# Will this change to a Trainium2 kernel pass its check?

The kernel runs 3 model parts in a row (w2v, aftf, olmo1) on the 8 cores of one Trainium2 chip. It is written with Tile and Bass and kept as a source tree under src/, which a build step joins into one file. The check builds it, runs it in the instruction-level simulator with the race detector on, and compares the outputs with a reference. The source before the change passes.

## The change

~~~diff
--- a/src/common/mlp.py
+++ b/src/common/mlp.py
@@ -44,16 +44,16 @@
             s.last(e, out, a.pair[3])
             banks.give(e.tick(copy(out[:, r0 : r0 + nr, T * (j % 4) : T * (j % 4) + T], ps.rearrange("p (s t) -> p s t", t=T))))
             yield
-def run(K, p, ups=(), downs=(), beside=None, loads=()):
+def run(K, p, ups=(), downs=(), beside=None, loads=(), each=1):
     a = K.A
     with section(K, f"mlp_{p.hid}_{len(ups)}{len(downs)}") as s:
         banks = Banks(K, s)
         if beside:
             beside.into(s, (4,))
-        for other, steps in ((None, up(K, s, p, banks, ups)), (beside, down(K, s, p, banks, downs))):
+        for steps in (up(K, s, p, banks, ups), down(K, s, p, banks, downs)):
             for _ in steps:
                 if banks.i == 1:
                     K.stream.put(K, s, loads, (s.pe, 1))
-                if other:
-                    other.step()
+                for _ in range(each if beside else 0):
+                    beside.step()
 
--- a/src/olmo1/enter.py
+++ b/src/olmo1/enter.py
@@ -1,6 +1,5 @@
 from src.common import norms
 from src.common.section import section
-from src.common.types import ALU
 from src.olmo1.config import EPS
 def run(K, y):
     nc, a = K.nc, K.A
@@ -13,7 +12,7 @@
         s.last(s.pool, a["power"])
 def columns(K):
     nc, a = K.nc, K.A
-    z, z3, vec = a["zg2"], a["z3_s"], a["vec3"]
+    z, z3 = a["zg2"], a["z3_s"]
     x = z[0:32, :].rearrange("p (f k) -> p f k", k=8)
     with section(K, "columns_olmo1") as s:
         for half, clock in enumerate((s.dve, s.act)):
@@ -21,13 +20,9 @@
             for k in range(4):
                 step = nc.tensor.transpose(ps[:, 32 * k : 32 * k + 32], x[:, :, 4 * half + k], a["ident"][0:32, 0:32])
             clock.wait(s.pe.tick(step))
-            for k in range(8):
-                c, src = 8 * (k // 4) + 4 * half + k % 4, ps[:, 32 * (k % 4) : 32 * (k % 4) + 32]
-                if half:
-                    step = nc.scalar.mul(z3[:, c, :], src, vec[:, c : c + 1])
-                else:
-                    step = nc.vector.tensor_scalar(out=z3[:, c, :], in0=src, scalar1=vec[:, c : c + 1], scalar2=None, op0=ALU.mult)
-            s.free(clock.tick(step), z3, a.pair[2], vec)
+            copy = (nc.vector.tensor_copy, nc.scalar.copy)[half]
+            step = copy(z3[:, 4 * half : 4 * half + 4, :], ps[:, 0:128].rearrange("p (k t) -> p k t", k=4))
+            s.free(clock.tick(step), z3, a.pair[2])
         for h in range(2):
             step = nc.vector.tensor_copy(a["y2c"][:, 4 * h : 4 * h + 4, :].rearrange("p s n -> p (s n)"), a["y2"][0:32, :])
         s.dve.tick(step)
--- /dev/null
+++ b/src/olmo1/fold.py
@@ -0,0 +1,22 @@
+from src.common.types import ACTF, ALU
+class Fold:
+    def __init__(self, K, c):
+        self.K, self.c, self.i, self.added = K, c, 0, []
+        self.todo = [(w, k) for w in ("up", "gate") for k in range(8)]
+    def into(self, s, _):
+        self.s, self.added = s, []
+    def step(self):
+        if self.i == len(self.todo):
+            return
+        (w, k), a, s = self.todo[self.i], self.K.A, self.s
+        low, high, g, t = a[f"{w}{self.c}0"], a[f"{w}{self.c}1"], a["vec3"], a[f"ft{self.c}{self.i % 2}"]
+        nc = self.K.nc
+        s.act.wait(*self.added[-2:-1])
+        done = s.act.tick(nc.scalar.activation(out=t[:, :], in_=high[:, k, :], func=ACTF.Copy, scale=g[:, 8 + k : 9 + k]))
+        s.dve.wait(done)
+        step = nc.vector.scalar_tensor_tensor(out=low[:, k, :], in0=low[:, k, :], scalar=g[:, k : k + 1], in1=t[:, :], op0=ALU.mult, op1=ALU.add)
+        self.added.append(s.dve.tick(step))
+        s.last(s.act, high, g, t)
+        s.last(s.dve, low, g, t)
+        self.i += 1
+
--- a/src/olmo1/gateup.py
+++ b/src/olmo1/gateup.py
@@ -8,11 +8,11 @@
         for j in range(2):
             ps, sg = a.pair[(2 * q + j) % 4], a[f"sg{j}"]
             for i, w in enumerate(("gate", "up")):
-                for c in range(16):
-                    piece = a[f"{w}{half}{c // 8}"]
-                    lhsT = piece[:, c % 8, :].rearrange("p (m j) -> p m j", j=4)[:, :, 2 * (q % 2) + j]
+                for c in range(8):
+                    piece = a[f"{w}{half}0"]
+                    lhsT = piece[:, c, :].rearrange("p (m j) -> p m j", j=4)[:, :, 2 * (q % 2) + j]
                     s.last(s.pe, piece)
-                    step = nc.tensor.matmul(ps[:, i, 0:256], lhsT=lhsT, rhs=z[:, :, 32 * c : 32 * c + 32], start=c == 0, stop=c == 15)
+                    step = nc.tensor.matmul(ps[:, i, 0:256], lhsT=lhsT, rhs=z[:, :, 32 * c : 32 * c + 32], start=c == 0, stop=c == 7)
                 full = s.pe.tick(step)
                 if s.pe.n == 1:
                     K.stream.put(K, s, loads, full)
--- a/src/olmo1/plan.py
+++ b/src/olmo1/plan.py
@@ -6,8 +6,10 @@
 PLAN = {
     **{n: (o * KB, (128, 8, 512), BF16, SINCE.get(n, 2), 15 if o < 16 else 16) for n, o in AT.items()},
     **{n: (o * KB, (128, 4, 4, 256), BF16, since, 17) for n, (o, since) in DOWN.items()},
-    "z3_s": (67 * KB, (128, 16, 32), BF16, 15, 16),
-    "z3_d": (135 * KB, (128, 8, 512), BF16, 11, 16),
+    **{f"ft0{i}": ((16 + 2 * i) * KB, (128, 512), F32, 6, 6) for i in range(2)},
+    **{f"ft1{i}": ((62 + 2 * i) * KB, (128, 512), F32, 12, 15) for i in range(2)},
+    "z3_s": (67 * KB, (128, 8, 32), BF16, 15, 16),
+    "z3_d": (135 * KB, (128, 8, 256), BF16, 11, 16),
     "sel": (44 * KB, (32, 224), BF16, 14, 17),
     "sel_f": (45 * KB, (32, 224), F32, 14, 14),
     "y2c": (102 * KB, (32, 8, 256), BF16, 15, 16),
--- a/src/schedule.py
+++ b/src/schedule.py
@@ -6,6 +6,7 @@
 from src.common.context import Kernel
 from src.olmo1 import down, gateup
 from src.olmo1 import enter as olmo1_enter
+from src.olmo1 import fold as olmo1_fold
 from src.olmo1 import load as olmo1_load
 from src.olmo1 import plan as olmo1_plan
 from src.w2v import attend, load, qkv
@@ -46,22 +47,24 @@
         both = attend.Attend(K, (w2v.A, w2v.B))
         attend.steps(K, both, 12)
         scatter(K, "mixA_d", "mixA_s")
+        olmo1_load.cast(K)
         attend.steps(K, both, 4)
         project.matmuls(K, A)
         project.norm(K, A)
         project.columns(K, A)
         gather(K, "hA_d", "hA_s")
+        load_(K, "olmo1_0", olmo1_load.gate_up(K, "gate00", "gate01", "up00", "up01"))
         attend.steps(K, both, 4)
-        mlp.run(K, A, range(4), loads=olmo1_load.gate_up(K, "gate00", "gate01", "up00", "up01"))
-        mlp.run(K, A, downs=range(4))
+        fold = olmo1_fold.Fold(K, 0)
+        mlp.run(K, A, range(4), beside=fold, each=2)
+        mlp.run(K, A, downs=range(4), beside=fold)
         scatter(K, "pA_d0", "pA_s0")
-        mlp.run(K, A, downs=range(4, 8))
+        mlp.run(K, A, downs=range(4, 8), beside=fold)
         pA = scatter(K, "pA_d1", "pA_s1", later=True)
         attend.steps(K, both, 5)
         pA()
         scatter(K, "mixB_d", "mixB_s")
         aftf_load.cast(K)
-        olmo1_load.cast(K)
     with exchange.round_of(K, 6, "x1_d", "hB_d", "mix2_d", "h2_d0", "h2_d1", "y0_root"):
         finish.run(K, A, ("stg2", 0))
         enter.run(K, a["yA"])
@@ -75,39 +78,41 @@
         warm.run(K, 40)
         mix.run(K, aftf_load.late(K))
         scatter(K, "mix2_d", "mix2_s")
-        mlp.run(K, B, range(3))
+        mlp.run(K, B, (0, 1), loads=olmo1_load.gate_up(K, "up10"))
         project.matmuls(K, P)
         project.norm(K, P)
-        mlp.run(K, B, (3,))
+        mlp.run(K, B, (2,))
         for p in (C, D):
             project.columns(K, p)
             gather(K, p.hd, p.h)
         stores.send_stripes(K, a["y0_root"], w2v.A.stripes, a["yA"])
-        mlp.run(K, B, downs=(0, 1, 2, 3))
-    with exchange.round_of(K, 3, "p2_0_d0", "p2_0_d1", "z3_d"):
-        mlp.run(K, C, range(4), range(4), loads=olmo1_load.gate_up(K, "gate10", "up10", "up11") + olmo1_load.down(K, "dn00", "dn01"))
+        mlp.run(K, B, (3,), (0, 1))
+    with exchange.round_of(K, 5, "p2_0_d0", "p2_0_d1", "z3_d", "pB_d0", "pB_d1"):
+        mlp.run(K, C, range(4), range(4), loads=olmo1_load.gate_up(K, "gate10", "up11"))
         scatter(K, "p2_0_d0", "p2_0_s0")
         mlp.run(K, C, downs=range(4, 8))
         scatter(K, "p2_0_d1", "p2_0_s1")
-        mlp.run(K, D, range(4))
+        mlp.run(K, B, downs=(2, 3, 4))
         finish.run(K, C, ("stg2", 2))
         olmo1_enter.run(K, a["y2"])
-        mlp.run(K, B, downs=(4, 5))
+        mlp.run(K, B, downs=(5, 6))
         olmo1_enter.columns(K)
         z3 = gather(K, "z3_d", "z3_s", later=True)
-        mlp.run(K, B, downs=(6, 7))
-        mlp.run(K, D, downs=range(8))
+        mlp.run(K, B, downs=(7,))
+        fold = olmo1_fold.Fold(K, 1)
+        mlp.run(K, D, range(4), beside=fold, loads=olmo1_load.gate_up(K, "gate11"))
         z3()
-        load_(K, "olmo1_late", olmo1_load.gate_up(K, "gate11") + olmo1_load.down(K, "dn10"))
-    with exchange.round_of(K, 7, "hid3_d0", "hid3_d1", "pB_d0", "pB_d1", "p2_1_d0", "p2_1_d1", "res3"):
-        gateup.quarter(K, 0)
-        gather(K, "hid3_d0", "hid3_s0")
         scatter(K, "pB_d0", "pB_s0")
         scatter(K, "pB_d1", "pB_s1")
-        gateup.quarter(K, 1, olmo1_load.down(K, "dn11"))
+    with exchange.round_of(K, 5, "hid3_d0", "hid3_d1", "p2_1_d0", "p2_1_d1", "res3"):
+        gateup.quarter(K, 0, olmo1_load.down(K, "dn00", "dn01", "dn11"))
+        gather(K, "hid3_d0", "hid3_s0")
+        gateup.quarter(K, 1)
         gather(K, "hid3_d1", "hid3_s1")
+        mlp.run(K, D, downs=range(8), beside=fold, each=2)
         scatter(K, "p2_1_d0", "p2_1_s0")
         scatter(K, "p2_1_d1", "p2_1_s1")
+        load_(K, "olmo1_late", olmo1_load.down(K, "dn10"))
         scatter(K, "res3", "y2c")
         down.selector(K)
     with exchange.round_of(K, 6, "hid3_d2", "hid3_d3", "y0_root", "y1_root", "y2_root0", "y2_root1"):
~~~

## Review

The diff adds tiles ft00 to ft11 and resizes z3_s and z3_d in src/olmo1/plan.py, so placement is the first thing to settle. This call reads that plan file: at which offsets and for which phases do the weights, z3_s, z3_d and the new ft tiles live?

~~~text
$ cat -n src/olmo1/plan.py | sed -n '1,60p'
1	from src.common.types import BF16, F32
2	KB = 1024
3	AT = {"gate00": 0, "gate01": 8, "up00": 46, "up01": 54, "gate10": 86, "gate11": 94, "up10": 16, "up11": 114}
4	SINCE = {"gate10": 10, "gate11": 12, "up10": 11, "up11": 13}
5	DOWN = {"dn00": (70, 13), "dn01": (78, 13), "dn10": (26, 15), "dn11": (165, 16)}
6	PLAN = {
7	    **{n: (o * KB, (128, 8, 512), BF16, SINCE.get(n, 2), 15 if o < 16 else 16) for n, o in AT.items()},
8	    **{n: (o * KB, (128, 4, 4, 256), BF16, since, 17) for n, (o, since) in DOWN.items()},
9	    "z3_s": (67 * KB, (128, 16, 32), BF16, 15, 16),
10	    "z3_d": (135 * KB, (128, 8, 512), BF16, 11, 16),
11	    "sel": (44 * KB, (32, 224), BF16, 14, 17),
12	    "sel_f": (45 * KB, (32, 224), F32, 14, 14),
13	    "y2c": (102 * KB, (32, 8, 256), BF16, 15, 16),
14	    "res3": (122 * KB, (32, 8, 256), BF16, 15, 17),
15	    **{f"hid3_s{q}": ((62 + q) * KB, (128, 2, 256), BF16, 16, 17) for q in range(4)},
16	    **{f"hid3_d{q}": ((127, 156, 0, 8)[q] * KB, (128, 8, 512), BF16, 16, 17) for q in range(4)},
17	    "sg0": (193 * KB, (128, 256), F32, 16, 16),
18	    "sg1": (194 * KB, (128, 256), F32, 16, 16),
19	    **{f"y3_{i}": (66 * KB + 512 * i, (128, 256), BF16, 17, 17) for i in range(2)},
20	    "vec3": (197 * KB + 320, (128, 16), F32, 0, 15),
21	    "vec3_b": (197 * KB + 384, (128, 16), BF16, 0, 5),
22	}
~~~

The change puts ft00 and ft01 at 16 and 18 KB for phase 6, and ft10 and ft11 at 62 and 64 KB for phases 12 to 15, while vec3 ends at phase 15. The phase numbers need the schedule named in the diff. This call reads src/schedule.py: in which order do the sections run and what else is loaded?

~~~text
$ cat -n src/schedule.py | sed -n '1,80p'
1	from src.aftf import enter, mix, near
2	from src.aftf import groups as aftf_groups
3	from src.aftf import load as aftf_load
4	from src.aftf import plan as aftf_plan
5	from src.common import arena, consts, exchange, finish, mlp, project, stores, warm
6	from src.common.context import Kernel
7	from src.olmo1 import down, gateup
8	from src.olmo1 import enter as olmo1_enter
9	from src.olmo1 import load as olmo1_load
10	from src.olmo1 import plan as olmo1_plan
11	from src.w2v import attend, load, qkv
12	from src.w2v import enter as w2v_enter
13	from src.w2v import config as w2v
14	from src.w2v import plan as w2v_plan
15	from src.w2v.groups import GROUP
16	PLAN = {**consts.PLAN, **w2v_plan.PLAN, **aftf_plan.PLAN, **olmo1_plan.PLAN}
17	def run(tc, ins, outs):
18	    nc = tc.nc
19	    with nc.sbuf_tensor("arena", [128, arena.SIZE // 4], arena.F32) as slab:
20	        K = Kernel(tc, ins, outs, arena.Arena(nc, slab, PLAN))
21	        with tc.manual_schedule():
22	            stages(K)
23	def stages(K):
24	    a, load_ = K.A, K.stream.issue
25	    A, B, (C, D), P = GROUP["A"], GROUP["B"], aftf_groups.STRIPES, aftf_groups.PROJECT
26	    load_(K, "first", load.first(K))
27	    K.read_rank()
28	    load.norm_vectors(K)
29	    consts.make(K)
30	    load_(K, "heads", load.entered(K) + load.heads(K) + aftf_load.positions(K) + load.kept(K))
31	    load.other_vectors(K)
32	    with exchange.round_of(K, 6, "h0_1", "mixA_d", "mixB_d", "hA_d", "pA_d0", "pA_d1"):
33	        load.cast(K, 0, 16)
34	        w2v_enter.run(K)
35	        gather(K, "h0_1", "h0_s")
36	        load.biases(K)
37	        load.cast(K, 16, 39)
38	        near.weigh(K)
39	        qkv.run(K, 0)
40	        near.flip(K)
41	        load.residual(K)
42	        qkv.run(K, 1, load.second(K) + aftf_load.early(K))
43	        aftf_load.vectors(K)
44	        olmo1_load.vectors(K)
45	        aftf_load.biases(K)
46	        both = attend.Attend(K, (w2v.A, w2v.B))
47	        attend.steps(K, both, 12)
48	        scatter(K, "mixA_d", "mixA_s")
49	        attend.steps(K, both, 4)
50	        project.matmuls(K, A)
51	        project.norm(K, A)
52	        project.columns(K, A)
53	        gather(K, "hA_d", "hA_s")
54	        attend.steps(K, both, 4)
55	        mlp.run(K, A, range(4), loads=olmo1_load.gate_up(K, "gate00", "gate01", "up00", "up01"))
56	        mlp.run(K, A, downs=range(4))
57	        scatter(K, "pA_d0", "pA_s0")
58	        mlp.run(K, A, downs=range(4, 8))
59	        pA = scatter(K, "pA_d1", "pA_s1", later=True)
60	        attend.steps(K, both, 5)
61	        pA()
62	        scatter(K, "mixB_d", "mixB_s")
63	        aftf_load.cast(K)
64	        olmo1_load.cast(K)
65	    with exchange.round_of(K, 6, "x1_d", "hB_d", "mix2_d", "h2_d0", "h2_d1", "y0_root"):
66	        finish.run(K, A, ("stg2", 0))
67	        enter.run(K, a["yA"])
68	        project.matmuls(K, B)
69	        project.columns(K, aftf_groups.ENTER)
70	        x1 = gather(K, "x1_d", "x1_s", later=True)
71	        project.norm(K, B)
72	        project.columns(K, B)
73	        x1()
74	        gather(K, "hB_d", "hB_s")
75	        warm.run(K, 40)
76	        mix.run(K, aftf_load.late(K))
77	        scatter(K, "mix2_d", "mix2_s")
78	        mlp.run(K, B, range(3))
79	        project.matmuls(K, P)
80	        project.norm(K, P)
~~~

The plan gave spans in phase numbers, and the diff's third schedule hunk reaches past line 80. This call reads the rest of src/schedule.py: which sections and exchange rounds follow, and what surrounds the moved mlp and gateup sections?

~~~text
$ cat -n src/schedule.py | sed -n '81,150p'
81	        mlp.run(K, B, (3,))
82	        for p in (C, D):
83	            project.columns(K, p)
84	            gather(K, p.hd, p.h)
85	        stores.send_stripes(K, a["y0_root"], w2v.A.stripes, a["yA"])
86	        mlp.run(K, B, downs=(0, 1, 2, 3))
87	    with exchange.round_of(K, 3, "p2_0_d0", "p2_0_d1", "z3_d"):
88	        mlp.run(K, C, range(4), range(4), loads=olmo1_load.gate_up(K, "gate10", "up10", "up11") + olmo1_load.down(K, "dn00", "dn01"))
89	        scatter(K, "p2_0_d0", "p2_0_s0")
90	        mlp.run(K, C, downs=range(4, 8))
91	        scatter(K, "p2_0_d1", "p2_0_s1")
92	        mlp.run(K, D, range(4))
93	        finish.run(K, C, ("stg2", 2))
94	        olmo1_enter.run(K, a["y2"])
95	        mlp.run(K, B, downs=(4, 5))
96	        olmo1_enter.columns(K)
97	        z3 = gather(K, "z3_d", "z3_s", later=True)
98	        mlp.run(K, B, downs=(6, 7))
99	        mlp.run(K, D, downs=range(8))
100	        z3()
101	        load_(K, "olmo1_late", olmo1_load.gate_up(K, "gate11") + olmo1_load.down(K, "dn10"))
102	    with exchange.round_of(K, 7, "hid3_d0", "hid3_d1", "pB_d0", "pB_d1", "p2_1_d0", "p2_1_d1", "res3"):
103	        gateup.quarter(K, 0)
104	        gather(K, "hid3_d0", "hid3_s0")
105	        scatter(K, "pB_d0", "pB_s0")
106	        scatter(K, "pB_d1", "pB_s1")
107	        gateup.quarter(K, 1, olmo1_load.down(K, "dn11"))
108	        gather(K, "hid3_d1", "hid3_s1")
109	        scatter(K, "p2_1_d0", "p2_1_s0")
110	        scatter(K, "p2_1_d1", "p2_1_s1")
111	        scatter(K, "res3", "y2c")
112	        down.selector(K)
113	    with exchange.round_of(K, 6, "hid3_d2", "hid3_d3", "y0_root", "y1_root", "y2_root0", "y2_root1"):
114	        for q in (2, 3):
115	            gateup.quarter(K, q)
116	            gather(K, f"hid3_d{q}", f"hid3_s{q}")
117	        finish.run(K, B)
118	        finish.run(K, D)
119	        stores.send_stripes(K, a["y0_root"], w2v.B.stripes, a["yB"])
120	        stores.send_stripes(K, a["y1_root"], ((0, 1), (256, 1)), a["y2"])
121	        stores.store(K, 0, a["y0_root"])
122	        stores.store(K, 1, a["y1_root"])
123	        for i in range(2):
124	            down.run(K, i)
125	            stores.send_columns(K, a[f"y2_root{i}"], a[f"y3_{i}"])
126	    for i in range(2):
127	        stores.store(K, 2, a[f"y2_root{i}"], 128 * i)
128	def gather(K, dst, src, later=False):
129	    return exchange.gather(K, K.A[dst][:, :, :], K.A[src][:, :, :], later)
130	def scatter(K, dst, src, later=False):
131	    return exchange.scatter(K, K.A[dst][:, :, :], K.A[src][:, :, :], later)
~~~

The schedule lines show sections in order but not what phase number each one gets. The diff lets mlp.run step the Fold in up and down loops. This call reads src/common/mlp.py: how many steps do up and down yield, and which tiles, banks and waits do they use?

~~~text
$ cat -n src/common/mlp.py | sed -n '1,60p'
1	from src.common.section import section
2	from src.common.types import ACTF
3	def chunks(T):
4	    n = 8 if 8 * T <= 512 else 4
5	    return [(r, n) for r in range(0, 8, n)]
6	class Banks:
7	    def __init__(self, K, s):
8	        self.K, self.s, self.i, self.emptied = K, s, 0, []
9	    def take(self, n):
10	        self.s.pe.wait(*self.emptied[-2:-1] if self.i > 1 else ())
11	        self.i += 1
12	        return self.K.A.bank(6 + (self.i - 1) % 2)[:, 0:n]
13	    def give(self, mark):
14	        self.emptied.append(mark)
15	        return mark
16	def up(K, s, p, banks, tiles):
17	    nc, a, T = K.nc, K.A, p.T
18	    h, w, hid = a[p.hd], a[p.wup], a[p.hid]
19	    for j in tiles:
20	        for r0, nr in chunks(T):
21	            ps = banks.take(nr * T)
22	            for k in range(8):
23	                cols = h[:, r0 : r0 + nr, T * k : T * k + T]
24	                mm = nc.tensor.matmul(ps, lhsT=w[:, k, 128 * j : 128 * j + 128], rhs=cols, start=k == 0, stop=k == 7)
25	            s.act.wait(s.pe.tick(mm))
26	            b, out = a[p.vec][:, p.bup + j : p.bup + j + 1], hid[:, j, r0 * T : r0 * T + nr * T]
27	            s.last(s.pe, h, w)
28	            s.last(s.act, hid, a[p.vec], a.pair[3])
29	            banks.give(s.act.tick(nc.scalar.activation(out=out, in_=ps, func=ACTF.Gelu_apprx_tanh, bias=b)))
30	            yield
31	def down(K, s, p, banks, tiles):
32	    nc, a, T = K.nc, K.A, p.T
33	    w, hid = a[p.wdn], a[p.hid]
34	    s.pe.wait(*banks.emptied[-1:])
35	    for j in tiles:
36	        for r0, nr in chunks(T):
37	            ps = banks.take(nr * T)
38	            for k in range(4):
39	                mm = nc.tensor.matmul(ps, lhsT=w[:, k, 128 * j : 128 * j + 128], rhs=hid[:, k, r0 * T : r0 * T + nr * T], start=k == 0, stop=k == 3)
40	            e, copy = ((s.dve, nc.vector.tensor_copy), (s.act, nc.scalar.copy))[banks.i % 2]
41	            e.wait(s.pe.tick(mm))
42	            out = a[f"{p.ps}{j // 4}"]
43	            s.last(s.pe, w, hid)
44	            s.last(e, out, a.pair[3])
45	            banks.give(e.tick(copy(out[:, r0 : r0 + nr, T * (j % 4) : T * (j % 4) + T], ps.rearrange("p (s t) -> p s t", t=T))))
46	            yield
47	def run(K, p, ups=(), downs=(), beside=None, loads=()):
48	    a = K.A
49	    with section(K, f"mlp_{p.hid}_{len(ups)}{len(downs)}") as s:
50	        banks = Banks(K, s)
51	        if beside:
52	            beside.into(s, (4,))
53	        for other, steps in ((None, up(K, s, p, banks, ups)), (beside, down(K, s, p, banks, downs))):
54	            for _ in steps:
55	                if banks.i == 1:
56	                    K.stream.put(K, s, loads, (s.pe, 1))
57	                if other:
58	                    other.step()
~~~

The schedule builds the arena from src/common/arena.py and the PLAN spans, and the diff adds spans to it. This call reads src/common/arena.py: how is a tile's byte range guarded against its predecessors, and are the phase numbers used at run time or only checked?

~~~text
$ cat -n src/common/arena.py | sed -n '1,80p'
1	from src.common.types import BF16, F32
2	SIZE = 207 * 1024
3	PAIRS = 4
4	def width(shape, dtype):
5	    n = 4 if dtype == F32 else 2
6	    for d in shape[1:]:
7	        n *= d
8	    return n
9	def check(plan):
10	    rows = [(o, o + width(s, t), a, b, n) for n, (o, s, t, a, b) in plan.items()]
11	    for i, (lo, hi, a, b, n) in enumerate(rows):
12	        assert hi <= SIZE and lo % 32 == 0, f"{n} ends at {hi}"
13	        for lo2, hi2, a2, b2, n2 in rows[:i]:
14	            assert hi <= lo2 or hi2 <= lo or b < a2 or b2 < a, f"{n} and {n2} share bytes in stages {max(a, a2)}..{min(b, b2)}"
15	class Arena:
16	    def __init__(self, nc, slab, plan):
17	        check(plan)
18	        base = nc.lookup_mloc(slab).addr
19	        self.t = {n: nc.alloc_sbuf_tensor_at(n, list(s), t, offset=base + o) for n, (o, s, t, _, _) in plan.items()}
20	        for name, shape in (("y0_root", [1280, 1024]), ("y1_root", [512, 1024]), ("y2_root0", [128, 2048]), ("y2_root1", [128, 2048])):
21	            self.t[name] = nc.dram_tensor(name, shape, BF16)
22	        self.pair = [nc.alloc_psum_tensor(f"pair{i}", [128, 2, 512], F32) for i in range(PAIRS)]
23	    def __getitem__(self, name):
24	        return self.t[name]
25	    def bank(self, i):
26	        return self.pair[i // 2][:, i % 2, :]
27	    def half(self, i):
28	        return self.pair[i // 2][:, i % 2, :].bitcast(BF16)
~~~

The Fold calls s.last, s.act.wait, s.dve.wait and tick from src/common/section.py, named in the imports of the diff. This call reads that file: what do last, free, wait and tick register, and what does a section wait for on entry and exit?

~~~text
$ cat -n src/common/section.py | sed -n '1,80p'
1	from contextlib import contextmanager
2	ENGINES = ("tensor", "scalar", "vector", "gpsimd")
3	def whole(t):
4	    return t[tuple(slice(None) for _ in t.shape)]
5	class Clock:
6	    def __init__(self, section, engine, sem):
7	        self.section, self.engine, self.sem, self.n, self.seen = section, engine, sem, 0, {}
8	    def tick(self, step):
9	        step.then_inc(self.sem, 1)
10	        self.n += 1
11	        return self, self.n
12	    def wait(self, *marks):
13	        for clock, n in marks:
14	            if clock.section is self.section and self.seen.get(clock, 0) < n:
15	                self.seen[clock] = n
16	                self.engine.wait_ge(clock.sem, n)
17	class Section:
18	    def __init__(self, nc, sems, done):
19	        self.done, self.at_end, self.loads = done, {}, {}
20	        self.sp = Clock(self, nc.sync, None)
21	        self.clocks = [Clock(self, getattr(nc, e), sem) for e, sem in zip(ENGINES, sems)]
22	        self.pe, self.act, self.dve, self.pool = self.clocks
23	    def free(self, mark, *tensors):
24	        self.done.setdefault((mark[0].sem, mark[1]), []).extend(map(whole, tensors))
25	    def last(self, clock, *tensors):
26	        for t in tensors:
27	            self.at_end[clock, t.name] = t
28	    def close(self):
29	        for (clock, _), t in self.at_end.items():
30	            self.free((clock, clock.n), t)
31	        for c in self.clocks:
32	            if c.n:
33	                self.done.setdefault((c.sem, c.n), [])
34	@contextmanager
35	def section(K, name):
36	    done = {}
37	    with K.nc.named_scope(name), K.tc.tile_critical(name=name, done=done):
38	        s = Section(K.nc, K.sems, done)
39	        yield s
40	        s.close()
~~~

Sections register releases by tile, and the arena only asserts declared stages, so stage numbers order nothing at run time. Open hazards from the diff: D downs now run after dn11 loads and hid3_d0 arrives; ft00, ft01 and up10 share the bytes from 16 to 20 KB; vec3 ends at 15; counts move between rounds. This call reads the merged src/aftf/plan.py: where do D's hidden tile, down weights and partials lie?

~~~text
$ cat -n src/aftf/plan.py | sed -n '1,60p'
1	from src.common.types import BF16, F32
2	KB = 1024
3	PLAN = {
4	    "pos": (42 * KB, (128, 4, 512), BF16, 0, 9),
5	    "nearT": (156 * KB + 256, (128, 1280), BF16, 0, 10),
6	    "wq2": (22 * KB, (128, 8, 128), BF16, 0, 10),
7	    "wk2": (24 * KB, (128, 8, 128), BF16, 0, 10),
8	    "wv2": (20 * KB, (128, 8, 128), BF16, 0, 10),
9	    "wup2": (26 * KB, (128, 8, 512), BF16, 0, 14),
10	    "wdn2": (34 * KB, (128, 4, 1024), BF16, 0, 14),
11	    "wo2": (70 * KB, (128, 8, 1024), BF16, 8, 12),
12	    "x1_s": (123 * KB + 512, (128, 8, 64), BF16, 8, 10),
13	    "x1_d": (135 * KB, (128, 8, 512), BF16, 7, 10),
14	    "heT": (62 * KB, (128, 512), BF16, 10, 10),
15	    "hvT": (63 * KB, (128, 512), BF16, 10, 10),
16	    "sig": (64 * KB, (128, 512), BF16, 10, 10),
17	    "heN": (65 * KB, (128, 4, 128), BF16, 10, 10),
18	    "hvN": (66 * KB, (128, 4, 128), BF16, 10, 10),
19	    "rden": (114 * KB, (128, 512), F32, 10, 10),
20	    "mix2_s": (119 * KB, (128, 8, 64), BF16, 10, 12),
21	    "mix2_d": (120 * KB, (128, 8, 64), BF16, 10, 12),
22	    "xC": (110 * KB, (64, 1024), F32, 8, 15),
23	    "zg2": (205 * KB, (64, 1024), BF16, 8, 15),
24	    **{f"h2_s{h}": (124 * KB + 512 + 512 * h, (128, 8, 32), BF16, 12, 14) for h in range(2)},
25	    **{f"h2_d{h}": ((127 + 4 * h) * KB, (128, 8, 256), BF16, 10, 14) for h in range(2)},
26	    **{f"hid2_{h}": ((155 + 2 * h) * KB, (128, 4, 256), BF16, 14, 14) for h in range(2)},
27	    **{f"p2_{h}_s{j}": ((165 + 8 * h + 2 * j) * KB, (128, 8, 128), BF16, 14, 15) for h in range(2) for j in range(2)},
28	    **{f"p2_{h}_d{j}": ((169 + 8 * h + 2 * j) * KB, (128, 8, 128), BF16, 10, 15) for h in range(2) for j in range(2)},
29	    "y2": (42 * KB, (64, 1024), BF16, 15, 17),
30	    "bo2": (199 * KB, (64, 1024), BF16, 5, 8),
31	    "bd2": (201 * KB, (64, 1024), BF16, 5, 15),
32	    "vec2": (197 * KB + 160, (128, 40), F32, 0, 15),
33	    "vec2_b": (198 * KB, (128, 40), BF16, 0, 7),
34	    "stg2": (197 * KB + 512, (128, 3, 16), F32, 4, 15),
35	    "negmax": (198 * KB + 512, (128, 8), F32, 0, 10),
36	    "bkrow": (198 * KB + 128, (1, 128), BF16, 0, 10),
37	}
~~~

The aftf plan puts hid2_0 and hid2_1 at 155 and 157 KB, 2 KB each, and line 16 of the olmo1 plan puts hid3_d1 at 156 KB, 8 KB wide, so hid3_d1 covers hid2_1. The schedule names exchange.round_of and exchange.gather. This call reads src/common/exchange.py: what orders an arrival in hid3_d1 against reads on the receiving core?

~~~text
$ cat -n src/common/exchange.py | sed -n '1,80p'
1	from contextlib import contextmanager
2	from concourse import mybir
3	from concourse.replica_groups import get_cc_xor_peer_info
4	from src.common.section import whole
5	from src.common.types import CORES, GROUPS
6	@contextmanager
7	def round_of(K, transfers, *filled):
8	    outs = [whole(K.A[n]) for n in filled]
9	    with K.tc.collective(replica_groups=GROUPS, shared_outs=outs, sems=transfers) as cc:
10	        K.round = (cc, iter(cc.sems))
11	        yield
12	        assert next(K.round[1], None) is None, "the round has transfers left"
13	def send(K, dst, src, later, **how):
14	    cc, sems = K.round
15	    arrived = next(sems)
16	    with K.nc.named_scope("send_" + src.tensor.name):
17	        inc = cc.remote_dma_broadcast_einops(dst, src, remote_sem=arrived, **how)
18	        if later:
19	            return lambda: cc.wait_inc(arrived, inc, acquire=[dst], block_collective=True)
20	        cc.wait_inc(arrived, inc, acquire=[dst])
21	def gather(K, dst, src, later=False):
22	    flat = src if len(src.shape) == 2 else src.rearrange("p k t -> p (k t)")
23	    return send(K, dst, flat, later, repeat="R p c -> S p R c")
24	def scatter(K, dst, src, later=False):
25	    return send(K, dst, src, later, rearrange="R p S c -> S p R c")
26	def to_root(K, dst, parts):
27	    cc, sems = K.round
28	    arrived = next(sems)
29	    for place, src in parts(0):
30	        K.nc.gpsimd.dma_start(out=place, in_=src)
31	    for arm in K.tc.SwitchCoreId([mybir.EngineType.Pool], n=128):
32	        rank = arm.logical % CORES
33	        if rank:
34	            peer = get_cc_xor_peer_info(arm.logical, rank)
35	            for place, src in parts(rank):
36	                cc.remote_dma(place, src, remote_sem=arrived, pid=peer.peer_pid, routing_id=peer.peer_routing_id, dma_engine_mask=peer.peer_dma_mask)
37	        else:
38	            masks = [get_cc_xor_peer_info(arm.logical + r, r).peer_dma_mask for r in range(1, CORES)]
39	            cc.wait_entry_barrier(synchronizes=[whole(dst)])
40	            cc.wait_inc(arrived, len(parts(0)) * sum(m.bit_count() for m in masks), acquire=[whole(dst)])
~~~

The D group's tile names are needed, since the schedule takes C and D from aftf_groups.STRIPES and the plan gives only hid2_0 and hid2_1. This call searches src/ for hid2_, for the pB partials, and for the group fields: which hidden tile does D read in its downs, and where is pB_d placed?

~~~text
$ grep -rnE 'hid2_|"hidB|pB_|p\{|hid3_d|STRIPES|pA_|wdn2|"hid"|hidA' src
src/olmo1/down.py:15:            hid, c = a[f"hid3_d{j // 2}"], 256 * (j % 2) + 128 * i
src/olmo1/gateup.py:7:    with section(K, f"gateup{q}") as s:
src/olmo1/plan.py:16:    **{f"hid3_d{q}": ((127, 156, 0, 8)[q] * KB, (128, 8, 512), BF16, 16, 17) for q in range(4)},
src/schedule.py:25:    A, B, (C, D), P = GROUP["A"], GROUP["B"], aftf_groups.STRIPES, aftf_groups.PROJECT
src/schedule.py:32:    with exchange.round_of(K, 6, "h0_1", "mixA_d", "mixB_d", "hA_d", "pA_d0", "pA_d1"):
src/schedule.py:57:        scatter(K, "pA_d0", "pA_s0")
src/schedule.py:59:        pA = scatter(K, "pA_d1", "pA_s1", later=True)
src/schedule.py:102:    with exchange.round_of(K, 7, "hid3_d0", "hid3_d1", "pB_d0", "pB_d1", "p2_1_d0", "p2_1_d1", "res3"):
src/schedule.py:104:        gather(K, "hid3_d0", "hid3_s0")
src/schedule.py:105:        scatter(K, "pB_d0", "pB_s0")
src/schedule.py:106:        scatter(K, "pB_d1", "pB_s1")
src/schedule.py:108:        gather(K, "hid3_d1", "hid3_s1")
src/schedule.py:113:    with exchange.round_of(K, 6, "hid3_d2", "hid3_d3", "y0_root", "y1_root", "y2_root0", "y2_root1"):
src/schedule.py:116:            gather(K, f"hid3_d{q}", f"hid3_s{q}")
src/aftf/config.py:1:D, HID, TOKENS, STRIPES, MINE = 1024, 4096, 512, 2, 64
src/aftf/groups.py:7:        T=32, at=32 * h, z="zg2", h=f"h2_s{h}", vec="vec2", gain=GM, bias=BM, banks=((4, 5), (0, 2))[h], hd=f"h2_d{h}", wup="wup2", hid=f"hid2_{h}", bup=BUP,
src/aftf/groups.py:8:        wdn="wdn2", ps=f"p2_{h}_s", pd=f"p2_{h}_d", x="xC", y="y2",
src/aftf/groups.py:10:STRIPES = (stripe(0), stripe(1))
src/aftf/plan.py:10:    "wdn2": (34 * KB, (128, 4, 1024), BF16, 0, 14),
src/aftf/plan.py:26:    **{f"hid2_{h}": ((155 + 2 * h) * KB, (128, 4, 256), BF16, 14, 14) for h in range(2)},
src/aftf/load.py:21:        blocked(K, "wdn2", "aftf_w_mdown"),
src/w2v/groups.py:8:        after="bd1", banks=banks, hd=f"h{n}_d", wup="wup1", hid="hid" + n, bup=BUP, wdn="wdn1", ps=f"p{n}_s", pd=f"p{n}_d", y="y" + n, at=0,
src/w2v/plan.py:37:    "hidA": (159 * KB, (128, 4, 512), BF16, 6, 6),
src/w2v/plan.py:38:    "hidB": (159 * KB, (128, 4, 768), BF16, 9, 11),
src/w2v/plan.py:39:    **{f"pA_s{h}": (165 * KB + 4096 * h, (128, 8, 256), BF16, 6, 8) for h in range(2)},
src/w2v/plan.py:40:    **{f"pA_d{h}": (173 * KB + 4096 * h, (128, 8, 256), BF16, 0, 8) for h in range(2)},
src/w2v/plan.py:41:    **{f"pB_s{h}": (181 * KB + 6144 * h, (128, 8, 384), BF16, 11, 13) for h in range(2)},
src/w2v/plan.py:42:    **{f"pB_d{h}": (143 * KB + 6144 * h, (128, 8, 384), BF16, 11, 13) for h in range(2)},
src/w2v/attend.py:41:    q, kT, pair, p, att = a["q" + g.name], a["kT"], a.pair[i % 2], a[f"p{i % 4}"], a["att1"]
src/w2v/attend.py:58:    nc, p, att = K.nc, K.A[f"p{i % 4}"], K.A["att1"]
src/w2v/attend.py:65:    nc, p, ps = K.nc, K.A[f"p{i % 4}"], K.A.half(bank)
~~~

Groups line 7 makes D's hidden tile hid2_1, at 157 KB inside hid3_d1 at 156 to 164 KB, and exchange lines 17 to 20 send the gather and call cc.wait_inc with acquire on the destination. ft10 also covers hid3_s0 and hid3_s1. This call asks how lib/concourse treats shared_outs and acquire, and whether a read of bytes another tensor wrote is reported.

~~~text
$ grep -rnE 'shared_outs|acquire|(stale|clobber|uninitiali[sz]ed|overwritten|another tensor)' lib/concourse
(library or docs, not printed)
~~~

The search pointed to lib/concourse/kernels/custom_comms/quad_alltoall.py lines 752 to 757, where acquire is handed on as synchronizes. This call reads that file from line 690: does the wait order later local reads of the acquired bytes, and what does the entry barrier cover?

~~~text
$ cat -n lib/concourse/kernels/custom_comms/quad_alltoall.py | sed -n '690,768p'
(library or docs, not printed)
~~~

The printed lines so far do not show how the collective treats bytes under shared_outs or whether reads of another tensor's bytes are refused. This call searches docs for shared_outs, acquire, entry_barrier and wait_inc: what does the documentation say of a local read of received memory during a round?

~~~text
$ grep -rnE 'shared_outs|acquire|entry_barrier|another tensor|different tensor|other tensor|race detector|wait_inc' docs
(library or docs, not printed)
~~~

The quad_alltoall lines concern another kind of exchange, so they do not settle exchange.round_of. The run should answer: do D's downs read hid2_1 after hid3_d1 has replaced it?

## Verdict

1. The change moves D's downs from before gateup.quarter(0) to after gather hid3_d1. Groups line 7 makes D's hidden tile hid2_1; mlp.py line 39 reads it on the tensor engine.
2. aftf plan line 26 puts hid2_1 at 157 KB, 4*256*2 bytes = 2 KB. olmo1 plan line 16 puts hid3_d1 at 156 KB, 8*512*2 bytes = 8 KB, so 156 to 164 KB covers it. arena.py line 14 compares declared stages, 14 against 16, and accepts this.
3. Before, schedule lines 99 and 102 put the downs ahead of the round that fills hid3_d1. Now D's ups write hid2_1, peers write hid3_d1 over it, and the downs follow that gather in program order. The read likely finds another tensor's bytes: a bad read. A data race is the lesser possibility.
4. Fold(1) makes 4 steps in D's ups and up to 16 in its 8 downs, for 16 in todo; from the third step in a section on, a step waits through added[-2:-1] for the addition two steps before. The counts 5 and 5 match the transfers of each new round.
5. Open: ft10 at 62 KB covers hid3_s0 and hid3_s1 while their sends may still read; no line read closes that. Also open: how overwritten bytes are reported, and loads into reused ranges. Step 3 weighs most.

Forecast: bad read.

## The check

~~~text
tile_stack_w2v_aftf_olmo1.py: 37 modules, 1196 lines
E   concourse.bass_interp.WorkerFailure: Worker process crashed during simulation: 1 (exit code 1), 2 (exit code 1), 3 (exit code 1), 4 (exit code 1), 5 (exit code 1), 6 (exit code 1), 7 (exit code 1), 8 (exit code 1)
E   Worker 1 raised RuntimeError: Attempt to read data for sbuf tensor timed_kernel/hid2_1_184 (id: 97) accessed memory that's potentially conflicting with
E     - timed_kernel/hid3_d1_228 (debug: Some(OpDebugInfo(OpDebugInfoData { op_name: None, tensorizer_id: None, filename: Some("tile_stack_w2v_aftf_olmo1.py"), lineno: Some(396), bass_funcname: Some("common_arena__Arena.__init__"), kernel_name: Some("test_tile_stack_w2v_aftf_olmo1:timed_kernel"), 
E    [len(self.mem_ids) = 149]
E   caused by RuntimeError: in instruction I-2780: OpDebugInfo(OpDebugInfoData { op_name: None, tensorizer_id: None, filename: Some("tile_stack_w2v_aftf_olmo1.py"), lineno: Some(525), bass_funcname: Some("common_mlp__down"), kernel_name: Some("test_tile_stack_w2v_aftf_olmo1:timed_kernel/mlp_hid2_1_08"), 
E   (The other workers' errors are in this exception's `raised`, and on stderr.)
1 failed
~~~

## Finding the cause

The run answered yes: a read of hid2_1 in common_mlp__down, scope mlp_hid2_1_08, finds bytes last written through hid3_d1. The changed z3_d is 4 KB wide at 135 KB, which leaves 139 to 143 KB free of it. This call reads src/w2v/plan.py, which the schedule merges into PLAN: do its tiles leave that range free from D's ups on?

~~~text
$ cat -n src/w2v/plan.py | sed -n '1,70p'
1	from src.common.types import BF16, F32
2	KB = 1024
3	PLAN = {
4	    **{f"xt{t}": ((46 + 2 * t) * KB, (128, 1024), BF16, 0, 0) for t in range(5)},
5	    "xe1": (56 * KB, (80, 1024), BF16, 0, 0),
6	    "h0_s": (58 * KB, (128, 8, 80), BF16, 0, 1),
7	    "h0_0": (0, (128, 8, 640), BF16, 0, 1),
8	    "h0_1": (10 * KB, (128, 8, 640), BF16, 0, 1),
9	    "wq1": (121 * KB, (128, 8, 128), BF16, 0, 1),
10	    "wk1": (123 * KB, (128, 8, 128), BF16, 0, 1),
11	    "wv1": (125 * KB, (128, 8, 128), BF16, 0, 1),
12	    "vT": (190 * KB, (128, 640), BF16, 1, 1),
13	    "qA": (135 * KB, (128, 512), BF16, 1, 6),
14	    "qB": (136 * KB, (128, 768), BF16, 1, 6),
15	    "kT": (137 * KB + 512, (128, 1280), BF16, 1, 6),
16	    "v": (140 * KB, (128, 10, 128), BF16, 1, 6),
17	    "p0": (142 * KB + 512, (128, 640), BF16, 2, 6),
18	    "p1": (142 * KB + 1792, (128, 640), BF16, 2, 6),
19	    "p2": (142 * KB + 3072, (128, 640), BF16, 2, 6),
20	    "p3": (142 * KB + 4352, (128, 640), BF16, 2, 6),
21	    **{f"pT{i}": ((181 * KB, 147 * KB + 512)[i // 2] + 4480 * (i % 2), (128, 5, 448), BF16, 2, 6) for i in range(4)},
22	    "wo1": (70 * KB, (128, 8, 1024), BF16, 0, 7),
23	    "wup1": (86 * KB, (128, 8, 512), BF16, 0, 9),
24	    "wdn1": (94 * KB, (128, 4, 1024), BF16, 0, 11),
25	    "xA": (102 * KB, (64, 1024), F32, 0, 8),
26	    "xB": (106 * KB, (96, 1024), F32, 0, 13),
27	    "xAb": (110 * KB, (64, 1024), BF16, 0, 1),
28	    "xBb": (112 * KB, (96, 1024), BF16, 0, 1),
29	    "mixA_s": (114 * KB, (128, 8, 64), BF16, 2, 4),
30	    "mixA_d": (115 * KB, (128, 8, 64), BF16, 0, 4),
31	    "mixB_s": (116 * KB, (128, 8, 96), BF16, 3, 7),
32	    "mixB_d": (117 * KB + 512, (128, 8, 96), BF16, 0, 7),
33	    "hA_s": (121 * KB, (128, 8, 64), BF16, 4, 6),
34	    "hB_s": (122 * KB, (128, 8, 96), BF16, 7, 9),
35	    "hA_d": (127 * KB, (128, 8, 512), BF16, 0, 6),
36	    "hB_d": (143 * KB, (128, 8, 768), BF16, 7, 9),
37	    "hidA": (159 * KB, (128, 4, 512), BF16, 6, 6),
38	    "hidB": (159 * KB, (128, 4, 768), BF16, 9, 11),
39	    **{f"pA_s{h}": (165 * KB + 4096 * h, (128, 8, 256), BF16, 6, 8) for h in range(2)},
40	    **{f"pA_d{h}": (173 * KB + 4096 * h, (128, 8, 256), BF16, 0, 8) for h in range(2)},
41	    **{f"pB_s{h}": (181 * KB + 6144 * h, (128, 8, 384), BF16, 11, 13) for h in range(2)},
42	    **{f"pB_d{h}": (143 * KB + 6144 * h, (128, 8, 384), BF16, 11, 13) for h in range(2)},
43	    "yA": (193 * KB, (64, 1024), BF16, 8, 10),
44	    "yB": (195 * KB, (96, 1024), BF16, 13, 14),
45	    "vec1_b": (199 * KB, (128, 40), BF16, 0, 1),
46	    "vec1": (197 * KB, (128, 40), F32, 0, 13),
47	    "bo1": (66 * KB, (96, 1024), BF16, 0, 1),
48	    "bd1": (68 * KB, (96, 1024), BF16, 0, 13),
49	    "st1": (62 * KB + 512, (128, 6, 16), F32, 0, 1),
50	    "stg1": (197 * KB + 768, (128, 2, 16), F32, 4, 13),
51	    "att1": (63 * KB, (128, 20, 4), F32, 2, 6),
52	    "zg": (64 * KB, (96, 1024), BF16, 4, 7),
53	}
~~~

The schedule also merges consts.PLAN, which no printed line has shown. This call reads src/common/consts.py from the top: does a constant tile lie between 139 and 143 KB?

~~~text
$ cat -n src/common/consts.py | sed -n '1,40p'
1	from src.common.types import ALU, BF16, F32
2	KB = 1024
3	PLAN = {
4	    "ident": (203 * KB, (128, 128), BF16, 0, 17),
5	    "power": (203 * KB + 256, (128, 8), F32, 0, 17),
6	    "warm": (203 * KB + 288, (128, 8), F32, 0, 0),
7	    "ones": (204 * KB, (1, 512), BF16, 0, 17),
8	    "ident_f": (64 * KB + 512, (128, 128), F32, 0, 0),
9	}
10	def make(K):
11	    K.nc.gpsimd.memset(K.A["power"][:, :], -0.5)
12	    K.nc.scalar.copy(K.A["warm"][:, :], K.A["power"][:, :])
13	    nc, f, b = K.nc, K.A["ident_f"], K.A["ident"]
14	    nc.gpsimd.memset(f[:, :], 0.0)
15	    nc.gpsimd.affine_select(out=f[:, :], in_=f[:, :], pattern=[[-1, 128]], compare_op=ALU.not_equal, fill=1.0, base=0, channel_multiplier=1)
16	    nc.gpsimd.tensor_copy(b[:, :], f[:, :])
17	    nc.gpsimd.memset(K.A["ones"][:, :], 1.0)
~~~

The verdict output was cut to a few lines of the failure. This call searches check.log for the tensors that the workers name and for any race report: do the workers name hid2_1 and hid3_d1, or other pairs such as ft10 and hid3_s0?

~~~text
$ grep -rnE 'raised|potentially|timed_kernel/|Race|Error' check.log
17:RuntimeError: in instruction I-2780: OpDebugInfo(OpDebugInfoData { op_name: None, tensorizer_id: None, filename: Some("tile_stack_w2v_aftf_olmo1.py"), lineno: Some(525), bass_funcname: Some("common_mlp__down"), kernel_name: Some("test_tile_stack_w2v_aftf_olmo1:timed_kernel/mlp_hid2
33:RuntimeError: Attempt to read data for sbuf tensor timed_kernel/hid2_1_184 (id: 97) accessed memory that's potentially conflicting with
37:RuntimeError: in instruction I-2780: OpDebugInfo(OpDebugInfoData { op_name: None, tensorizer_id: None, filename: Some("tile_stack_w2v_aftf_olmo1.py"), lineno: Some(525), bass_funcname: Some("common_mlp__down"), kernel_name: Some("test_tile_stack_w2v_aftf_olmo1:timed_kernel/mlp_hid2
53:RuntimeError: Attempt to read data for sbuf tensor timed_kernel/hid2_1_184 (id: 97) accessed memory that's potentially conflicting with
57:RuntimeError: in instruction I-2780: OpDebugInfo(OpDebugInfoData { op_name: None, tensorizer_id: None, filename: Some("tile_stack_w2v_aftf_olmo1.py"), lineno: Some(525), bass_funcname: Some("common_mlp__down"), kernel_name: Some("test_tile_stack_w2v_aftf_olmo1:timed_kernel/mlp_hid2
73:RuntimeError: Attempt to read data for sbuf tensor timed_kernel/hid2_1_184 (id: 97) accessed memory that's potentially conflicting with
77:RuntimeError: in instruction I-2780: OpDebugInfo(OpDebugInfoData { op_name: None, tensorizer_id: None, filename: Some("tile_stack_w2v_aftf_olmo1.py"), lineno: Some(525), bass_funcname: Some("common_mlp__down"), kernel_name: Some("test_tile_stack_w2v_aftf_olmo1:timed_kernel/mlp_hid2
93:RuntimeError: Attempt to read data for sbuf tensor timed_kernel/hid2_1_184 (id: 97) accessed memory that's potentially conflicting with
97:RuntimeError: in instruction I-2780: OpDebugInfo(OpDebugInfoData { op_name: None, tensorizer_id: None, filename: Some("tile_stack_w2v_aftf_olmo1.py"), lineno: Some(525), bass_funcname: Some("common_mlp__down"), kernel_name: Some("test_tile_stack_w2v_aftf_olmo1:timed_kernel/mlp_hid2
113:RuntimeError: Attempt to read data for sbuf tensor timed_kernel/hid2_1_184 (id: 97) accessed memory that's potentially conflicting with
117:RuntimeError: in instruction I-2780: OpDebugInfo(OpDebugInfoData { op_name: None, tensorizer_id: None, filename: Some("tile_stack_w2v_aftf_olmo1.py"), lineno: Some(525), bass_funcname: Some("common_mlp__down"), kernel_name: Some("test_tile_stack_w2v_aftf_olmo1:timed_kernel/mlp_hid
133:RuntimeError: Attempt to read data for sbuf tensor timed_kernel/hid2_1_184 (id: 97) accessed memory that's potentially conflicting with
[cut]
~~~

The merged plans show no tile at 139 to 143 KB beyond x1_d, kT, v and p0, which end at stage 10 or earlier, and z3_d now ends at 139 KB. Each conflict line printed from check.log names hid2_1, and worker 1's report names hid3_d1 with it. The docs search pointed to 02-tile.md line 120 on section entry. This call asks whether entry also waits for a send still reading hid3_s1, which ft10 overlaps.

~~~text
$ cat -n docs/trainium-docs/programming-models/02-tile.md | sed -n '112,130p'
(library or docs, not printed)
~~~

Not yet looked up are the readers of x1_d, which held the freed range earlier, and the uses of z3_d. This call searches src/ for both names: which sections read them, and does the changed plan keep z3_d at 256 columns?

~~~text
$ grep -rnE 'x1_d|z3_d|zd|ft1|"kT"|\["v"\]' src
src/olmo1/gateup.py:5:    z, hid = a["z3_d"], a[f"hid3_s{q}"]
src/olmo1/plan.py:10:    **{f"ft1{i}": ((62 + 2 * i) * KB, (128, 512), F32, 12, 15) for i in range(2)},
src/olmo1/plan.py:12:    "z3_d": (135 * KB, (128, 8, 256), BF16, 11, 16),
src/schedule.py:68:    with exchange.round_of(K, 6, "x1_d", "hB_d", "mix2_d", "h2_d0", "h2_d1", "y0_root"):
src/schedule.py:73:        x1 = gather(K, "x1_d", "x1_s", later=True)
src/schedule.py:90:    with exchange.round_of(K, 5, "p2_0_d0", "p2_0_d1", "z3_d", "pB_d0", "pB_d1"):
src/schedule.py:100:        z3 = gather(K, "z3_d", "z3_s", later=True)
src/aftf/mix.py:7:    x = a["x1_d"][:, :, :].rearrange("p r (k h i) -> p k h r i", k=8, h=2)
src/aftf/mix.py:55:        s.last(s.pe, a["x1_d"], a["wk2"], a["wv2"], a["wq2"], a["bkrow"], a["ones"], a["ident"], a["nearT"])
src/aftf/plan.py:13:    "x1_d": (135 * KB, (128, 8, 512), BF16, 7, 10),
src/w2v/plan.py:15:    "kT": (137 * KB + 512, (128, 1280), BF16, 1, 6),
src/w2v/attend.py:41:    q, kT, pair, p, att = a["q" + g.name], a["kT"], a.pair[i % 2], a[f"p{i % 4}"], a["att1"]
src/w2v/attend.py:89:            step = nc.tensor.matmul(out[rows, :], lhsT=a["v"][:, 5 * b + r, rows], rhs=pT[:, r, 0:n], start=r == 0, stop=r == 4)
src/w2v/attend.py:90:            s.last(s.pe, pT, a["v"])
src/w2v/qkv.py:12:    vec, kT, v = a["vec1"], a["kT"], a["v"]
~~~

The entry rules read are for sections without done=, so those lines did not show whether ft10 waits for the send of hid3_s1. The grep showed mix.py as the reader of x1_d, whose span ends at stage 10, and z3_d at 256 columns. This patch moves hid2 into the freed bytes; does the check then find another bad read or a race on ft10?

The message names hid2_1, read in common_mlp__down within scope mlp_hid2_1_08, on bytes last written through hid3_d1. The aftf plan, line 26, puts hid2_1 at 157 to 159 KB; the olmo1 plan puts hid3_d1 at 156 to 164 KB (8*512*2 bytes = 8 KB). D's ups write hid2_1, then gather hid3_d1 fills the range from all cores, and only afterwards the moved mlp.run(K, D, downs=range(8), beside=fold, each=2) reads hid2_1. The move of that line behind gather hid3_d1 set it off, while the plan still declared hid2 dead after stage 14, so the assertion in arena.py passed. The change narrows z3_d to 8*256*2 bytes = 4 KB, which leaves 139 to 143 KB free for both hid2 tiles.

~~~diff
--- a/src/aftf/plan.py
+++ b/src/aftf/plan.py
@@ -23,7 +23,7 @@
     "zg2": (205 * KB, (64, 1024), BF16, 8, 15),
     **{f"h2_s{h}": (124 * KB + 512 + 512 * h, (128, 8, 32), BF16, 12, 14) for h in range(2)},
     **{f"h2_d{h}": ((127 + 4 * h) * KB, (128, 8, 256), BF16, 10, 14) for h in range(2)},
-    **{f"hid2_{h}": ((155 + 2 * h) * KB, (128, 4, 256), BF16, 14, 14) for h in range(2)},
+    **{f"hid2_{h}": ((139 + 2 * h) * KB, (128, 4, 256), BF16, 14, 16) for h in range(2)},
     **{f"p2_{h}_s{j}": ((165 + 8 * h + 2 * j) * KB, (128, 8, 128), BF16, 14, 15) for h in range(2) for j in range(2)},
     **{f"p2_{h}_d{j}": ((169 + 8 * h + 2 * j) * KB, (128, 8, 128), BF16, 10, 15) for h in range(2) for j in range(2)},
     "y2": (42 * KB, (64, 1024), BF16, 15, 17),
~~~

The build accepts the plan, and D's downs read the bytes that D's ups wrote in hid2_1, so the reported conflict is gone and the check likely passes. The remaining risk is ft10 at 62 KB, whose writes in D's downs may race with sends from hid3_s0 and hid3_s1.

~~~text
tile_stack_w2v_aftf_olmo1.py: 37 modules, 1196 lines
Relative error of output 0 in the simulator: 3.564e-03
Relative error of output 1 in the simulator: 4.761e-03
Relative error of output 2 in the simulator: 5.763e-03
1 passed
~~~

## Why

In src/schedule.py the change moves D's eight downs behind the gather into hid3_d1, while D's ups still write hid2_1 ahead of that gather. src/aftf/plan.py placed hid2_1 at 157 to 159 KB, and src/olmo1/plan.py places hid3_d1 at 156 to 164 KB. The assertion in src/common/arena.py compares declared stages, and 14 against 16 let the pair pass. The run failed at a read of hid2_1 in common_mlp__down, conflicting with hid3_d1. With the hid2 tiles at 139 and 141 KB and their declared end at 16, the check passed. In these kernels the read of hid2_1 held where D's downs came ahead of the gather into overlapping bytes, or where the two tiles shared no bytes, and failed where the downs followed a gather into shared bytes.

Read before the verdict: src/olmo1/plan.py:1-60, src/schedule.py:1-80, src/schedule.py:81-150, src/common/mlp.py:1-60, src/common/arena.py:1-80, src/common/section.py:1-80, src/aftf/plan.py:1-60, src/common/exchange.py:1-80, lib/concourse/kernels/custom_comms/quad_alltoall.py:690-768.
